# Will this change to a Trainium2 kernel pass its check?

The kernel runs 3 model parts in a row (switch, bloom560, glmedge) on the 8 cores of one Trainium2 chip. It is written with Tile and Bass and kept as a source tree under src/, which a build step joins into one file. The check builds it, runs it in the instruction-level simulator with the race detector on, and compares the outputs with a reference. The source before the change passes.

## The change

~~~diff
--- a/src/bloom/inputs.py
+++ b/src/bloom/inputs.py
@@ -3,11 +3,10 @@
 from src.common.linear import accumulate, evacuate
 from src.common.stream import Load, matrix
 BL_LOADS = [
-    Load("bl_wo", "sw.proj", matrix("bloom560_w_o"), 4, (0, 4)),
-    Load("bl_wo", "experts", matrix("bloom560_w_o"), 4, (4, 8)),
+    Load("bl_wo", "experts", matrix("bloom560_w_o"), 4),
     Load("bl_up", "experts", matrix("bloom560_w_up"), 2),
     Load("bl_down", "bl.qkv", matrix("bloom560_w_down"), 4, (0, 12)),
-    Load("bl_down", "bl.hot", matrix("bloom560_w_down"), 4, (12, 16)),
+    Load("bl_down", "bl.proj", matrix("bloom560_w_down"), 4, (12, 16)),
 ]
 def clear_folded(env, b):
     for key, slot in (("tail", "bl_tail"), ("ga", "bl_ga"), ("ba", "bl_ba")):
--- a/src/bloom/mlp.py
+++ b/src/bloom/mlp.py
@@ -64,7 +64,7 @@
 def odd_half(env, b, n):
     part = slice(n * 512, (n + 1) * 512)
     return b["link"].to_all(env.g["all"][:, part], b["y1"][0:HALF, part], [0, 1])
-def even_tokens(env, b):
+def even_tokens(env, b, home):
     for f in range(AHEAD, KF):
         up(env, b, f, of_both(b, False), lambda h: h[:, 2:4, :][:, ::-1, :])
         if f == AHEAD:
@@ -73,6 +73,7 @@
                 fold(env, i, "act")
     env.nc.scalar.preload_act_table_set(EXP_LN)
     b["link"].run(odd_half(env, b, 1))
+    b["link"].run(home())
     return sums(env, b, False, 0)
 def last_sums(env, b):
     sums(env, b, False, 1)()
--- a/src/bloom/output.py
+++ b/src/bloom/output.py
@@ -2,6 +2,10 @@
 from src.common.exchange import root_stores
 from src.common.kinds import P
 from src.common.order import by_place
+def clear(env, b, g):
+    g["y"] = env.sb("gl_y")
+    env.nc.gpsimd.memset(g["y"][:], 0.0)
+    env.nc.gpsimd.memset(b["every"][HALF:P, :, 512:1024], 0.0)
 def parts(env, b):
     (odd, _), (even, _) = by_place(env.outs[1], "i r d")
     return {"odd": (b["every"][0:HALF, :, :], b["y1"][0:HALF, :], odd)} | {
--- a/src/bloom/plan.py
+++ b/src/bloom/plan.py
@@ -38,6 +38,6 @@
     Slot("bl_theirs", (D,), "bl.hot", "gl.out"),
     Slot("bl_from", (D,), "bl.proj", "gl.out"),
     Slot("bl_y1", (D,), "bl.hot", "gl.out"),
-    Slot("bl_y1_every", (8, D), "bl.proj", "gl.out"),
+    Slot("bl_every", (8, D), "sw.combine", "gl.out"),
 ]
 
--- a/src/bloom/project.py
+++ b/src/bloom/project.py
@@ -4,8 +4,8 @@
 from src.common.kinds import ACT, ALU
 from src.common.linear import accumulate, halves, keep_warm
 def open_link(env, b, g):
-    b["pair"], b["from"], b["every"] = env.sb("bl_pair"), env.sb("bl_from"), env.sb("bl_y1_every")
-    env.nc.gpsimd.memset(b["every"][64:128, :, 512:1024], 0.0)
+    b["pair"], b["from"] = env.sb("bl_pair"), env.sb("bl_from")
+    g["all"], g["parts"] = env.sb("gl_all"), env.sb("gl_parts")
     b["link"] = Link(env, [b["pair"][:, 1].rearrange("p k t -> p (k t)"), b["from"][:], g["all"][:], g["parts"][:, :, :],
                            b["every"][:, :, :], g["y"][:, :, :]], 12, tied=False)
 def project_out(env, b):
--- a/src/bloom/qkv.py
+++ b/src/bloom/qkv.py
@@ -1,11 +1,12 @@
-from src.bloom.config import KQ
+from src.bloom.config import KQ, NEW
 from src.common.exchange import Link
 from src.common.kinds import F32, P
 from src.common.linear import evacuate, two_turns
 PARTS = ((0, 1), (1, 3), (3, 6))
 def open_share(env, t, b):
-    b["hall"], t["every"] = [env.sb(f"bl_hall{part}") for part in range(len(PARTS))], env.sb("sw_y0_every")
-    b["share"] = Link(env, [*(tile[:].rearrange("p r k t -> p r (k t)") for tile in b["hall"]), t["every"][:, :, :]],
+    b["hall"], b["every"] = [env.sb(f"bl_hall{part}") for part in range(len(PARTS))], env.sb("bl_every")
+    t["every"] = b["every"][:, :, 0:NEW]
+    b["share"] = Link(env, [*(tile[:].rearrange("p r k t -> p r (k t)") for tile in b["hall"]), t["every"]],
                       len(PARTS) + 1, stream="bloom")
 def share(env, t, b):
     link = b["share"]
@@ -13,7 +14,7 @@
                                 b["ht"][:, first:last, :].rearrange("p k t -> p (k t)"), "repeat", "R p x -> S p R x")
                  for tile, (first, last) in zip(b["hall"], PARTS)]:
         mark()
-    link.run(link.to_root(t["every"][:, :, :], t["y0"][:]))
+    link.run(link.to_root(t["every"], t["y0"][:]))
     link.close()
 class Projections:
     def __init__(self, env, b):
--- a/src/common/attention.py
+++ b/src/common/attention.py
@@ -87,7 +87,7 @@
         if step.finish:
             step.finish(self.bank)
             self.bank = None
-    def run(self, extra):
+    def run(self, extra, late=()):
         n, self.bank = len(self.units), None
         self.scores(0)
         for i in range(n + 5):
@@ -97,6 +97,8 @@
                 self.softmax(i)
             if i < len(extra):
                 extra[i]()
+            if n <= i < n + len(late):
+                late[i - n]()
             if n <= i < n + 3:
                 self.idle(2 if i == n else 1)
             if 3 <= i < n + 3:
--- a/src/common/exchange.py
+++ b/src/common/exchange.py
@@ -1,6 +1,7 @@
 from concourse.bass import Dst, RemoteDMATransfer, Src
 from src.common.kinds import GROUPS
 from src.common.routes import CROSSING, ENGINE_PAIRS, FAN_ENGINES, arms, engines_between, peer_of, rank_of, reach
+RING = 13
 class Link:
     def __init__(self, env, buffers, count=1, stream=None, tied=True):
         self.env = env
@@ -9,7 +10,6 @@
         self.cc = self.guard.__enter__()
         self.sems = list(self.cc.sems)
     def close(self):
-        assert not self.sems
         self.guard.__exit__(None, None, None)
     def take(self, count=1):
         taken, self.sems = self.sems[:count], self.sems[count:]
--- a/src/glm/inputs.py
+++ b/src/glm/inputs.py
@@ -1,9 +1,9 @@
 from src.common.stream import Load, matrix
 GL_LOADS = [
     Load("gl_gate", "bl.qkv", matrix("glmedge_w_gate"), 4),
-    Load("gl_up", "bl.proj", matrix("glmedge_w_up"), 4, (0, 12)),
+    Load("gl_up", "bl.proj", matrix("glmedge_w_up"), 4, (0, 8)),
+    Load("gl_up", "bl.hot", matrix("glmedge_w_up"), 4, (8, 16)),
     Load("gl_down", "bl.hot", matrix("glmedge_w_down"), 2, (0, 4)),
     Load("gl_down", "gl.hidden", matrix("glmedge_w_down"), 2, (4, 6)),
 ]
-GL_FIRST = [Load("gl_up", "bl.hot", matrix("glmedge_w_up"), 4, (12, 16))]
 
--- a/src/glm/output.py
+++ b/src/glm/output.py
@@ -2,9 +2,6 @@
 from src.common.kinds import ALU, F32, P
 from src.common.linear import accumulate
 from src.glm.config import OUT
-def clear(env, g):
-    g["all"], g["parts"], g["y"] = (env.sb(f"gl_{n}") for n in ("all", "parts", "y"))
-    env.nc.gpsimd.memset(g["y"][:], 0.0)
 def spread(env, b, g):
     return b["link"].broadcast(g["parts"][:], g["part"][:], "rearrange", "R p (S n) -> S p R n")
 def total(env, g):
--- a/src/glm/plan.py
+++ b/src/glm/plan.py
@@ -16,6 +16,6 @@
     Slot("gl_part", (D,), "gl.down", "gl.out"),
     Slot("gl_parts", (8, OUT), "bl.proj", "gl.out"),
     Slot("gl_sum", (OUT,), "gl.out", "gl.out"),
-    Slot("gl_y", (8, OUT), "bl.proj", "gl.out"),
+    Slot("gl_y", (8, OUT), "bl.attn", "gl.out"),
 ]
 
--- a/src/schedule.py
+++ b/src/schedule.py
@@ -28,7 +28,7 @@
          "bl.cold", "gl.hidden", "gl.down", "bl.last", "gl.out"]
 def run(tc, ins, outs):
     slots = COMMON_SLOTS + SW_SLOTS + BL_SLOTS + GL_SLOTS + attention_slots("sw") + attention_slots("bl")
-    env = Env(tc, ins, outs, slots, ORDER, sw_inputs.SW_LOADS + gl_inputs.GL_FIRST + bl_inputs.BL_LOADS + gl_inputs.GL_LOADS)
+    env = Env(tc, ins, outs, slots, ORDER, sw_inputs.SW_LOADS + bl_inputs.BL_LOADS + gl_inputs.GL_LOADS)
     with tc.manual_schedule():
         switch(env)
         bloom(env)
@@ -57,25 +57,23 @@
     bl_inputs.alibi(env, b)
     env.enter("sw.attn")
     t["v"] = env.sb("sw_v")
-    sw_attend.attend(env, t, sw_qkv.values(env, t))
+    sw_attend.attend(env, t, sw_qkv.values(env, t), sw_route.busiest(env, t))
     sw_attend.swap(env, t)
     env.enter("sw.proj")
+    sw_route.load_most(env, t)
     env.vec.turn(LATE, late, "v_late")
-    keep_warm(env, 3, "wide")
-    sw_route.busiest(env, t)
     sw_route.setup(env, t)
     keep_warm(env, 5)
     sw_project.project_out(env, t)
+    sw_combine.more_rounds(env, t)
     first = sw_experts.one_round(env, t, meanwhile=lambda: while_tokens_travel(env))
     env.enter("sw.combine")
-    sw_combine.more_rounds(env, t)
     bl_qkv.open_share(env, t, b)
-    keep_warm(env, 13, "wide")
+    keep_warm(env, 9, "wide")
     sw_combine.output(env, t, first, bl_norm.watch_first(env, t))
 def while_tokens_travel(env):
-    sw_route.turn_pickers(env, env.t)
     bl_inputs.load_rows(env, env.b)
-    keep_warm(env, 10)
+    keep_warm(env, 5)
     bl_inputs.fold(env, env.b)
 def bloom(env):
     t, b = env.t, env.b
@@ -90,23 +88,23 @@
     env.enter("bl.attn")
     bl_attend.open_swap(env, b)
     sw_combine.store(env, t)
+    bl_output.clear(env, b, env.g)
     bl_attend.attend(env, b, rest_of_v)
     bl_attend.swap(env, b)
+    env.enter("bl.proj")
+    bl_project.open_link(env, b, env.g)
     keep_warm(env, 12)
-    env.enter("bl.proj")
-    gl_output.clear(env, env.g)
-    bl_project.open_link(env, b, env.g)
     bl_project.project_out(env, b)
     env.enter("bl.hot")
     bl_mlp.odd_tokens(env, b)
     env.enter("bl.cold")
-    b["use"] = bl_mlp.even_tokens(env, b)
+    b["use"] = bl_mlp.even_tokens(env, b, lambda: bl_output.home(env, b, "odd"))
 def glm(env):
     b, g = env.b, env.g
     env.enter("gl.hidden")
     gl_prep.turn(env, g)
     b["use"]()
-    b["link"].run(bl_mlp.swap(b, False, 0), bl_output.home(env, b, "odd"))
+    b["link"].run(bl_mlp.swap(b, False, 0))
     gl_prep.scales(env, g)
     bl_output.store(env, b, "odd")
     gl_hidden.hidden(env, g)
--- a/src/switch/attend.py
+++ b/src/switch/attend.py
@@ -1,12 +1,12 @@
 import concourse.bass as bass
 from src.common.attention import Pipeline, Step, Unit
-from src.common.exchange import Link
+from src.common.exchange import RING, Link
 from src.common.kinds import P
 def prepare(env, t):
     t["mix_t"], t["mix_in"] = env.sb("sw_mix_t"), env.sb("sw_mix_in")
-    t["swap"] = Link(env, [t["mix_in"][:]])
+    t["swap"] = Link(env, [t["mix_in"][:]], RING)
     env.nc.gpsimd.memset(t["mix_t"][64:128, :, :], 0.0)
-def attend(env, t, extra):
+def attend(env, t, extra, late):
     nc = env.nc
     mix_t = t["mix_t"]
     def flip(i):
@@ -28,7 +28,7 @@
                     bias[:, first - P * i:first - P * i + 1024], 1024, head)
     steps = [Step([unit(i, head) for head in range(2 if i < 4 else 1)], flip(i), finish(i) if i % 4 == 3 else None)
              for i in range(8)]
-    Pipeline(env, "sw", steps).run(extra)
+    Pipeline(env, "sw", steps).run(extra, late)
 def swap(env, t):
     t["swap"].broadcast(t["mix_in"][:], t["mix_t"][:], "rearrange", "R p S t -> S p R t")()
     t["swap"].close()
--- a/src/switch/combine.py
+++ b/src/switch/combine.py
@@ -2,15 +2,16 @@
 from src.common.order import by_place
 from src.switch.config import ROUNDS, SLOTS
 from src.switch.experts import gather, one_round
-from src.switch.route import next_round
+from src.switch.route import to_round
 def more_rounds(env, t):
     with env.tc.If(t["most_here"] > SLOTS):
         for _ in range(ROUNDS - 1):
-            next_round(env, t)
+            to_round(env, t, 1)
             gather(env, t, t["x2"], *one_round(env, t))
+        to_round(env, t, 1 - ROUNDS)
 def output(env, t, first, then):
     t["y0"] = env.sb("sw_y0")
     gather(env, t, t["y0"], *first, then)
 def store(env, t):
-    root_stores(env, [(out, t["every"][part, :, :]) for out, part in by_place(env.outs[0], "i r d")])
+    root_stores(env, [(out, t["every"][part, :, :]) for out, part in by_place(env.outs[0], "r i d")])
 
--- a/src/switch/experts.py
+++ b/src/switch/experts.py
@@ -3,6 +3,7 @@
 from src.common.linear import accumulate, evacuate, halves
 from src.common.pipe import Job, Pipe
 from src.switch.config import D, EXPERTS, KD, KF, SLOTS, STACK
+from src.switch.route import turn_pickers
 COLS = EXPERTS * SLOTS
 HALF = SLOTS // STACK
 def dispatch(env, t):
@@ -70,6 +71,7 @@
     t["back"] = [env.sb(f"sw_back{j}") for j in range(STACK)]
     t["home"] = [env.sb(f"sw_home{j}" if meanwhile else f"sw_home_more{j}") for j in range(STACK)]
     dispatch(env, t)
+    turn_pickers(env, t)
     if meanwhile:
         env.w.open("experts", env.arrived(t["in"]))
         meanwhile()
--- a/src/switch/inputs.py
+++ b/src/switch/inputs.py
@@ -6,7 +6,7 @@
     Load("sw_gate", "start", matrix("switch_w_gate", 0), 2),
     Load("sw_up", "start", matrix("switch_w_up", 0), 2),
     Load("sw_down", "start", matrix("switch_w_down", 0), 3, (0, 6)),
-    Load("sw_down", "experts", matrix("switch_w_down", 0), 3, (6, 12)),
+    Load("sw_down", "sw.proj", matrix("switch_w_down", 0), 3, (6, 12)),
 ]
 def load_tokens(env, t):
     nc = env.nc
--- a/src/switch/plan.py
+++ b/src/switch/plan.py
@@ -30,17 +30,16 @@
     Slot("sw_h2", (D,), "sw.proj", "sw.combine"),
     Slot("sw_gates", (8, EXPERTS), "sw.norm", "sw.combine"),
     Slot("sw_gown", (EXPERTS,), "sw.norm", "sw.combine"),
-    Slot("sw_each", (EXPERTS,), "sw.proj", "sw.combine"),
-    Slot("sw_by_core", (16,), "sw.proj", "sw.combine"),
-    Slot("sw_mask", (8, EXPERTS), "sw.proj", "sw.combine"),
+    Slot("sw_each", (EXPERTS,), "sw.attn", "sw.combine"),
+    Slot("sw_by_core", (16,), "sw.attn", "sw.combine"),
+    Slot("sw_mask", (8, EXPERTS), "sw.attn", "sw.combine"),
     Slot("sw_mown", (EXPERTS,), "sw.proj", "sw.combine"),
-    Slot("sw_most", (2,), "sw.proj", "sw.combine", "f32"),
-    Slot("sw_rounds", (1,), "sw.proj", "sw.combine", "i32"),
+    Slot("sw_most", (2,), "sw.attn", "sw.combine", "f32"),
+    Slot("sw_rounds", (1,), "sw.attn", "sw.combine", "i32"),
     Slot("sw_pos", (EXPERTS,), "sw.proj", "sw.combine", "f32"),
     Slot("sw_pick", (SLOT_COLS,), "sw.proj", "sw.combine"),
     Slot("sw_gpick", (STACK, 128), "sw.proj", "sw.combine"),
     Slot("sw_gpick_t", (STACK, 128), "sw.proj", "sw.combine"),
-    Slot("sw_gpick_t_more", (STACK, 128), "sw.combine", "sw.combine"),
     Slot("sw_out", (8, KD * SLOTS), "sw.proj", "sw.combine"),
     Slot("sw_in", (8, KD * SLOTS), "sw.proj", "sw.combine"),
     Slot("sw_gate", (KD, F), "sw.norm", "sw.combine"),
@@ -50,8 +49,7 @@
     Slot("sw_act", (SLOT_COLS,), "sw.proj", "sw.combine", "f32", bufs=4),
     *(Slot(f"sw_back{j}", (D,), "sw.proj", "sw.combine") for j in range(STACK)),
     *(Slot(f"sw_home{j}", (D,), "sw.proj", "sw.combine") for j in range(STACK)),
-    *(Slot(f"sw_home_more{j}", (D,), "sw.combine", "sw.combine") for j in range(STACK)),
+    *(Slot(f"sw_home_more{j}", (D,), "sw.proj", "sw.proj") for j in range(STACK)),
     Slot("sw_y0", (D,), "sw.combine", "bl.attn"),
-    Slot("sw_y0_every", (8, D), "sw.combine", "bl.attn"),
 ]
 
--- a/src/switch/route.py
+++ b/src/switch/route.py
@@ -1,26 +1,27 @@
 from src.common.kinds import ALU, AX, BF16, F32, P, bcast
-from src.common.linear import keep_warm
 from src.switch.config import EXPERTS, SLOTS, STACK
 FAR = 4096.0
 def busiest(env, t):
     nc = env.nc
-    t["mask"], each, t["most"] = env.sb("sw_mask"), env.sb("sw_each"), env.sb("sw_most")
-    nc.vector.tensor_scalar(out=t["mask"][:], in0=t["gates"][:], scalar1=0.0, scalar2=None, op0=ALU.not_equal)
-    with nc.allow_low_precision("counts up to 8"):
-        nc.vector.reduce_sum(out=each[:], in_=t["mask"][:].rearrange("p n e -> p e n"), axis=AX.X)
-    ps = env.ps("low", [P, EXPERTS], F32)
-    nc.tensor.matmul(ps[:], lhsT=env.consts.block[:], rhs=each[:], start=True, stop=True)
-    keep_warm(env, 4, "wide")
-    nc.vector.reduce_max(out=t["most"][:, 0:1], in_=ps[:], axis=AX.X)
-    flat = env.sb("sw_by_core")
-    nc.vector.tensor_copy(out=flat[:, 0:1], in_=t["most"][:, 0:1])
-    row = env.ps("low", [P, P], F32)
-    nc.tensor.matmul(row[0:1, :], lhsT=flat[:, 0:1], rhs=env.consts.ident[:], start=True, stop=True)
-    keep_warm(env, 2, "wide")
-    nc.vector.reduce_max(out=t["most"][0:1, 1:2], in_=row[0:1, :], axis=AX.X)
-    t["rounds"] = env.sb("sw_rounds")
-    nc.vector.tensor_copy(out=t["rounds"][0:1, :], in_=t["most"][0:1, 1:2])
-    t["most_here"] = nc.values_load(t["rounds"][0:1, 0:1], min_val=0, max_val=P)
+    t["mask"], t["each"], t["most"], t["flat"], t["rounds"] = (
+        env.sb("sw_" + n) for n in ("mask", "each", "most", "by_core", "rounds"))
+    def mask():
+        nc.vector.tensor_scalar(out=t["mask"][:], in0=t["gates"][:], scalar1=0.0, scalar2=None, op0=ALU.not_equal)
+        with nc.allow_low_precision("counts up to 8"):
+            nc.vector.reduce_sum(out=t["each"][:], in_=t["mask"][:].rearrange("p n e -> p e n"), axis=AX.X)
+    def by_core():
+        ps = env.ps("mid", [P, EXPERTS], F32)
+        nc.tensor.matmul(ps[:], lhsT=env.consts.block[:], rhs=t["each"][:], start=True, stop=True)
+        nc.vector.reduce_max(out=t["most"][:, 0:1], in_=ps[:], axis=AX.X)
+        nc.vector.tensor_copy(out=t["flat"][:, 0:1], in_=t["most"][:, 0:1])
+    def most():
+        row = env.ps("mid", [P, P], F32)
+        nc.tensor.matmul(row[0:1, :], lhsT=t["flat"][:, 0:1], rhs=env.consts.ident[:], start=True, stop=True)
+        nc.vector.reduce_max(out=t["most"][0:1, 1:2], in_=row[0:1, :], axis=AX.X)
+        nc.vector.tensor_copy(out=t["rounds"][0:1, :], in_=t["most"][0:1, 1:2])
+    return [mask, by_core, most]
+def load_most(env, t):
+    t["most_here"] = env.nc.values_load(t["rounds"][0:1, 0:1], min_val=0, max_val=P)
 def places(env, t):
     nc = env.nc
     t["mown"], t["pos"] = env.sb("sw_mown"), env.sb("sw_pos")
@@ -39,8 +40,8 @@
         out=gpick[:].rearrange("p j (e c) -> p e j c", e=EXPERTS),
         in0=pick[:].rearrange("p (e j c) -> p e j c", e=EXPERTS, j=STACK),
         in1=t["gown"][:].unsqueeze(2).unsqueeze(3).broadcast_to([P, EXPERTS, STACK, SLOTS // STACK]), op=ALU.mult)
-def turn_pickers(env, t, more=""):
-    t["gpick_t"] = env.sb("sw_gpick_t" + more)
+def turn_pickers(env, t):
+    t["gpick_t"] = env.sb("sw_gpick_t")
     flipped = env.ps("low", [P, STACK, P], BF16)
     for j in range(STACK):
         env.nc.tensor.transpose(flipped[:, j, :], t["gpick"][:, j, :], env.consts.ident[:])
@@ -50,8 +51,7 @@
     for n in ("pick", "gpick"):
         t[n] = env.sb("sw_" + n)
     pickers(env, t)
-def next_round(env, t):
-    env.nc.vector.tensor_scalar(out=t["pos"][:], in0=t["pos"][:], scalar1=-float(SLOTS), scalar2=None, op0=ALU.add)
+def to_round(env, t, step):
+    env.nc.vector.tensor_scalar(out=t["pos"][:], in0=t["pos"][:], scalar1=-float(SLOTS) * step, scalar2=None, op0=ALU.add)
     pickers(env, t)
-    turn_pickers(env, t, "_more")
 
~~~

## Review

The diff merges sw_y0_every and bl_y1_every into one tile, bl_every, and swaps "i r d" for "r i d" in the store of src/switch/combine.py. Which lines of src/ write, clear, read or reorder this tile, and where are by_place, root_stores and to_root defined and called?

~~~text
$ grep -rnE 'every|by_place|root_stores|to_root|gl_y|g\["y"\]|"bl_y1"|\["y1"\]' src
src/bloom/output.py:2:from src.common.exchange import root_stores
src/bloom/output.py:4:from src.common.order import by_place
src/bloom/output.py:6:    (odd, _), (even, _) = by_place(env.outs[1], "i r d")
src/bloom/output.py:7:    return {"odd": (b["every"][0:HALF, :, :], b["y1"][0:HALF, :], odd)} | {
src/bloom/output.py:8:        n: (b["every"][HALF:P, :, cols], b["y1"][HALF:P, cols], even[:, :, cols])
src/bloom/output.py:11:    every, mine, _ = parts(env, b)[part]
src/bloom/output.py:12:    return b["link"].to_root(every, mine)
src/bloom/output.py:14:    every, _, out = parts(env, b)[part]
src/bloom/output.py:15:    root_stores(env, [(out, every)])
src/bloom/output.py:22:    b["link"].run(b["link"].to_root(g["y"][:, :, :], g["sum"][:]), home(env, b, 1))
src/bloom/output.py:23:    every, _, out = parts(env, b)[1]
src/bloom/output.py:24:    env.nc.scalar.dma_start(out=out, in_=every)
src/bloom/output.py:25:    env.nc.sync.dma_start(out=env.outs[2][:, :].rearrange("t (r n) -> t r n", r=8), in_=g["y"][:, :, :])
src/bloom/mlp.py:35:    return env.nc.vector.tensor_tensor(out=b["y1"][own, part], in0=b["x2"][own, part], in1=b["from"][own, part], op=ALU.add)
src/bloom/mlp.py:37:    b["hid"], b["theirs"], b["y1"], b["turn"] = env.sb("bl_hid"), env.sb("bl_theirs"), env.sb("bl_y1"), 0
src/bloom/mlp.py:66:    return b["link"].to_all(env.g["all"][:, part], b["y1"][0:HALF, part], [0, 1])
src/bloom/project.py:7:    b["pair"], b["from"], b["every"] = env.sb("bl_pair"), env.sb("bl_from"), env.sb("bl_y1_every")
src/bloom/project.py:8:    env.nc.gpsimd.memset(b["every"][64:128, :, 512:1024], 0.0)
src/bloom/project.py:10:                           b["every"][:, :, :], g["y"][:, :, :]], 12, tied=False)
src/bloom/plan.py:40:    Slot("bl_y1", (D,), "bl.hot", "gl.out"),
src/bloom/plan.py:41:    Slot("bl_y1_every", (8, D), "bl.proj", "gl.out"),
src/bloom/qkv.py:7:    b["hall"], t["every"] = [env.sb(f"bl_hall{part}") for part in range(len(PARTS))], env.sb("sw_y0_every")
src/bloom/qkv.py:8:    b["share"] = Link(env, [*(tile[:].rearrange("p r k t -> p r (k t)") for tile in b["hall"]), t["every"][:, :, :]],
src/bloom/qkv.py:16:    link.run(link.to_root(t["every"][:, :, :], t["y0"][:]))
src/switch/plan.py:55:    Slot("sw_y0_every", (8, D), "sw.combine", "bl.attn"),
src/switch/combine.py:1:from src.common.exchange import root_stores
src/switch/combine.py:2:from src.common.order import by_place
src/switch/combine.py:15:    root_stores(env, [(out, t["every"][part, :, :]) for out, part in by_place(env.outs[0], "i r d")])
src/common/order.py:4:def by_place(out, dims):
src/common/exchange.py:42:    def to_root(self, every, mine):
src/common/exchange.py:46:            self.cc.remote_dma(every[:, rank_of(arm), :], mine, remote_sem=sem, pid=root.pnc, routing_id=root.rid,
src/common/exchange.py:49:                self.cc.wait_inc(sem, sum(engines_between(r, 0) for r in range(8)), acquire=[every])
src/common/exchange.py:51:def root_stores(env, stores):
src/glm/output.py:6:    g["all"], g["parts"], g["y"] = (env.sb(f"gl_{n}") for n in ("all", "parts", "y"))
src/glm/output.py:7:    env.nc.gpsimd.memset(g["y"][:], 0.0)
src/glm/plan.py:19:    Slot("gl_y", (8, OUT), "bl.proj", "gl.out"),
~~~

The grep showed to_root at src/common/exchange.py line 42, with acquire=[every] in its wait at line 49, and root_stores at line 51; by_place is at src/common/order.py line 4. From the diff's dropped assert and count RING: how does Link take semaphores, which core and partitions does to_root fill, and what does root_stores issue on which queues?

~~~text
$ cat -n src/common/exchange.py | sed -n '1,80p'
1	from concourse.bass import Dst, RemoteDMATransfer, Src
2	from src.common.kinds import GROUPS
3	from src.common.routes import CROSSING, ENGINE_PAIRS, FAN_ENGINES, arms, engines_between, peer_of, rank_of, reach
4	class Link:
5	    def __init__(self, env, buffers, count=1, stream=None, tied=True):
6	        self.env = env
7	        self.guard = env.tc.collective(replica_groups=GROUPS, shared_outs=buffers, sems=count, stream=stream,
8	                                       alternate_barrier_sems=not tied)
9	        self.cc = self.guard.__enter__()
10	        self.sems = list(self.cc.sems)
11	    def close(self):
12	        assert not self.sems
13	        self.guard.__exit__(None, None, None)
14	    def take(self, count=1):
15	        taken, self.sems = self.sems[:count], self.sems[count:]
16	        assert len(taken) == count, "open the link with more semaphores"
17	        return taken
18	    def broadcast(self, dst, src, kind, pattern):
19	        (sem,) = self.take()
20	        count = self.cc.remote_dma_broadcast_einops(dst, src, remote_sem=sem, **{kind: pattern})
21	        return lambda: self.cc.wait_inc(sem, count, acquire=[dst])
22	    def run(self, *steps):
23	        for arm in arms(self.env):
24	            for send, _ in steps:
25	                send(arm)
26	        for _, mark in steps:
27	            mark()
28	    def to_peer(self, dst, src):
29	        (sem,) = self.take()
30	        def send(arm):
31	            peer, mask = peer_of(arm)
32	            self.cc.remote_dma(dst, src, remote_sem=sem, pid=peer.pnc, routing_id=peer.rid, dma_engine_mask=mask)
33	        return send, lambda: self.cc.wait_inc(sem, 16, acquire=[dst])
34	    def to_all(self, dst, src, senders):
35	        (sem,) = self.take()
36	        rows = src.shape[0]
37	        def send(arm):
38	            if rank_of(arm) in senders:
39	                first = senders.index(rank_of(arm)) * rows
40	                self.cc.remote_dma_fused(fan_out(arm, sem, dst[first:first + rows], src))
41	        return send, lambda: self.cc.wait_inc(sem, len(senders) * FAN_ENGINES, acquire=[dst])
42	    def to_root(self, every, mine):
43	        (sem,) = self.take()
44	        def send(arm):
45	            root, mask = reach(arm, 0)
46	            self.cc.remote_dma(every[:, rank_of(arm), :], mine, remote_sem=sem, pid=root.pnc, routing_id=root.rid,
47	                               dma_engine_mask=mask)
48	            if not rank_of(arm):
49	                self.cc.wait_inc(sem, sum(engines_between(r, 0) for r in range(8)), acquire=[every])
50	        return send, lambda: None
51	def root_stores(env, stores):
52	    for arm in arms(env):
53	        if not rank_of(arm):
54	            for out, src in stores:
55	                env.nc.gpsimd.dma_start(out=out, in_=src)
56	def fan_out(arm, recv, slot, src):
57	    near, far = ([pair for pair in ENGINE_PAIRS if bool(pair & CROSSING) == crosses] for crosses in (False, True))
58	    sends = []
59	    for to in range(8):
60	        core, _ = reach(arm, to)
61	        mask = (near if to // 4 == rank_of(arm) // 4 else far).pop()
62	        sends.append(RemoteDMATransfer(srcs=[Src(src)], dma_engine_mask=mask,
63	                                       dsts=[Dst(slot, rid=core.rid, pnc=core.pnc, write_sem=recv.sem)]))
64	    return sends
~~~

The grep showed by_place called on outs[0] in src/switch/combine.py line 15 and on outs[1] in src/bloom/output.py line 6. The diff changes the dims string of the first from "i r d" to "r i d". What views does by_place give, and in which axis order do they pair with the tile's partition, rank and column axes?

~~~text
$ cat -n src/common/order.py | sed -n '1,30p'
1	from concourse import mybir
2	from src.common.kinds import P
3	PLACES = ((1, slice(0, P // 2)), (0, slice(P // 2, P)))
4	def by_place(out, dims):
5	    by_parity = out[:, :].rearrange(f"(r i two) d -> two {dims}", r=8, two=2)
6	    return [(by_parity[parity], part) for parity, part in PLACES]
7	def after(env, late, early, sync=True, why="order by hand"):
8	    late = late if isinstance(getattr(late, "ins", ()), tuple) else late.ins
9	    kind = mybir.DependencyClass.Sync if sync else mybir.DependencyClass.NoSync
10	    env.tc.add_manual_dep(late, early.ins.name, mybir.DependencyInfo(kind, mybir.DependencyReason.DATA), reason=why)
~~~

The lines answered: by_place gives a [64, 8, d] view for "i r d", matching tile[part, :, :] in axis order, and "r i d" gives [8, 64, d]; root_stores passes both to gpsimd.dma_start unchanged (exchange.py line 55). From that pair: does the library compare the shapes of out and in_ in a DMA, and where?

~~~text
$ grep -rnE 'def dma_start|def _?dma_|assert.*(out|dst)\w*\.shape.*==|(out|dst|in_|src)\w*\.shape *!=|shape mismatch|same shape|Shape mismatch|shapes must' lib/concourse
(library or docs, not printed)
~~~

The Link lines showed that the semaphores come from tc.collective through cc.sems, with count 13 in the diff's RING but one take by swap in src/switch/attend.py. From that call: where does the library define collective, its sems, shared_outs and barrier alternation?

~~~text
$ grep -rnE 'def collective|alternate_barrier_sems|shared_outs|class .*Collective|sem_ring|_sem_pool|num_sems|collective_sems|next_sem' lib/concourse
(library or docs, not printed)
~~~

The first grep did not show a DMA shape comparison (78 hits, 40 printed, dma_start's definition absent). The second pointed to TileCollectiveContext in lib/concourse/tile.py from line 603, with shared semantics at 619. From the diff's RING and dropped assert: how are semaphores shared or rotated among links, and what does entry wait for?

~~~text
$ cat -n lib/concourse/tile.py | sed -n '603,682p'
(library or docs, not printed)
~~~

The Link constructor was seen to pass the kind of sharing to tc.collective, and root_stores hands dma_start two views of unlike order. From that pair: where is dma_start defined or bound in the library, and what does it say of differing shapes between out and in_?

~~~text
$ grep -rnE 'dma_start\(.*(self|\*,)|def dma_start|dma_start.*(shape|element)|DMA.*(shapes|same number of elements|element count)|dma.*(shapes|num_elements|balance)' lib/concourse/bass_rust.pyi
grep: lib/concourse/bass_rust.pyi: No such file or directory
~~~

The last pattern gave nothing: no file of that name exists. The collective docstring showed a ready signal waiting, among other things, until its own slots have counted every arrival already declared for them, save settled ones, so spare RING slots likely add only waits. For the "r i d" view: where is dma_start declared in lib/concourse?

~~~text
$ grep -rnE 'def dma_start\(|def dma_start$|InstDMA\w*\(.*:|[Dd][Mm][Aa].{0,60}(unequal|mismatch|differing shape|same shape|same number of elem|shapes (differ|match))' lib/concourse
(library or docs, not printed)
~~~

Nothing printed so far settled whether a DMA with out [8, 64, d] and in_ [64, 8, d] is accepted. From the changed dims string in src/switch/combine.py: what do the documents under docs say about shapes or element order of the two sides of dma_start?

~~~text
$ grep -rnE 'dma_start.*shape|[Dd][Mm][Aa].*(same shape|shapes|element count|number of elements|element order|flatten)|(same shape|shapes|element count).*[Dd][Mm][Aa]' docs
(library or docs, not printed)
~~~

The docs hits did not speak of unlike shapes. The library grep pointed to lib/concourse/bass_primitives_rust.pyi line 401 for dma_start. From that declaration: does its text refuse out and in_ of different shapes, or describe how elements are paired?

~~~text
$ cat -n lib/concourse/bass_primitives_rust.pyi | sed -n '395,465p'
(library or docs, not printed)
~~~

The declaration at lines 401-415 gave only parameters, so whether unlike shapes are refused stays undecided. Earlier greps named InstDMACopy in mybir.pyi and, apart from it, the simulator file lib/concourse/bass_interp.py. From those names: does the simulator compare shapes of the two sides of a copy, or reshape one to the other?

~~~text
$ grep -rnE 'InstDMACopy|reshape\((out|dst|self\.\w+|tuple\(out)\w*\.shape|balance|num_elements\(?\)? *[!=]=|\.size *[!=]= *\w+\.size|def .*[dD][mM][aA]_?[cC]opy' lib/concourse/bass_interp.py
(library or docs, not printed)
~~~

That grep did not show a shape comparison or reshape in the simulator, so refusal stays open. From root_stores' dma_start, the diff's NEW and HALF, and the env.sb slots it moves: do passing DMAs in src/ pair unlike shapes, how wide is NEW, where is HALF bound, and which lines clear tiles?

~~~text
$ grep -rnE 'dma_start\(|def sb\b|NEW\b|HALF\b.*=|import.*HALF|gpsimd\.memset|^D = |D, .* = ' src
src/bloom/norm.py:1:from src.bloom.config import EPS, KD, KQ, NEW
src/bloom/norm.py:29:    t["row"].centred(xh[:, 0:NEW], t["y0"][:])
src/bloom/norm.py:32:    flipped = [turn_blocks(env, bank, xh[:, k:NEW], KQ // 2, KQ, env.consts.natural) for bank, k in (("mid", 0), ("low", KQ // 2))]
src/bloom/config.py:1:D = 1024
src/bloom/config.py:3:NEW = 768
src/bloom/config.py:4:KQ = NEW // 128
src/bloom/config.py:5:TAIL = (D - NEW) // KQ
src/bloom/output.py:1:from src.bloom.mlp import HALF, finish
src/bloom/output.py:24:    env.nc.scalar.dma_start(out=out, in_=every)
src/bloom/output.py:25:    env.nc.sync.dma_start(out=env.outs[2][:, :].rearrange("t (r n) -> t r n", r=8), in_=g["y"][:, :, :])
src/bloom/inputs.py:1:from src.bloom.config import D, KQ, MASKED, NEW, SPAN, TAIL
src/bloom/inputs.py:15:        env.nc.gpsimd.memset(b[key][:], 0.0)
src/bloom/inputs.py:19:        src, run, left = ins[name], KQ * width, (D - NEW - TAIL * KQ) * width
src/bloom/inputs.py:21:        dmas.append((second[0:TAIL, 0:run], rows(src, NEW * width, [[run, TAIL], [1, run]])))
src/bloom/inputs.py:22:        dmas.append((second[TAIL:TAIL + 1, 0:left], rows(src, NEW * width + TAIL * run, [[run, 1], [1, left]])))
src/bloom/inputs.py:59:    nc.gpsimd.dma_start(out=raw[:], in_=rows(ins["bloom560_slope"], 0, [[0, P], [1, 2]]))
src/bloom/mlp.py:8:HALF = P // 2
src/bloom/mlp.py:13:    env.nc.scalar.activation(out=blocks(b["hid"][:, f, :].rearrange("p (a t) -> p a t", t=HALF)), in_=bank[:],
src/bloom/project.py:8:    env.nc.gpsimd.memset(b["every"][64:128, :, 512:1024], 0.0)
src/switch/experts.py:7:HALF = SLOTS // STACK
src/switch/experts.py:77:    assert HALF == 16
src/switch/config.py:2:D = 768
src/switch/inputs.py:16:        nc.sync.dma_start(out=t["x"][:, i:i + 2, :], in_=x[:, i:i + 2, :])
src/switch/inputs.py:20:        env.nc.scalar.dma_start(out=t["g_a"][:], in_=env.ins["switch_g_a"][:].rearrange("(p k) -> p k", p=P))
src/switch/inputs.py:28:    nc.sync.dma_start(out=t["bias_a"][:], in_=rows(bias, env.half * ROW, [[1, P], [1, BIAS_A]]))
src/switch/inputs.py:29:    nc.sync.dma_start(out=t["bias_b"][:], in_=rows(bias, 2 * ROW + 512 - env.half * 512, [[1, P], [1, BIAS_B]]))
src/switch/inputs.py:36:            nc.sync.dma_start(out=tile[part, :], in_=src)
src/switch/project.py:5:HALF = D // 2
src/switch/attend.py:8:    env.nc.gpsimd.memset(t["mix_t"][64:128, :, :], 0.0)
src/common/stream.py:28:                self.env.nc.sync.dma_start(out=dst, in_=src).then_inc(sem, 16)
src/common/consts.py:22:        nc.gpsimd.memset(tile[:], keep)
src/common/consts.py:29:        nc.gpsimd.memset(tile[:], 0.0)
src/common/consts.py:42:        nc.gpsimd.memset(block[:], 1.0)
src/common/env.py:31:    def sb(self, name):
src/common/attention.py:22:    def sb(self, name):
src/common/exchange.py:55:                env.nc.gpsimd.dma_start(out=out, in_=src)
src/glm/config.py:1:D = 2048
src/glm/output.py:7:    env.nc.gpsimd.memset(g["y"][:], 0.0)
src/glm/plan.py:2:from src.glm.config import D, FC, HALF_D, KD, KF, OUT
src/glm/hidden.py:5:HALF = FC // 2
(42 lines in all)
~~~

The lines gave NEW = 768 (src/bloom/config.py 3) and HALF = P // 2 (src/bloom/mlp.py 8); they did not settle whether unlike DMA shapes are accepted. Placement, the late attention steps and RING's semaphores stay open. Does the changed store of outs[0] give wrong values, as the axis orders indicate?

## Verdict

1. The change joins sw_y0_every and bl_y1_every into bl_every, moves links, clears and loads, and in src/switch/combine.py gives by_place "r i d" where it gave "i r d".
2. src/common/order.py 4-6 splits the out rows as (r i two) and pairs each parity with half of the partitions. "i r d" gives a [64, 8, d] view, "r i d" gives [8, 64, d].
3. to_root (src/common/exchange.py 46) writes every[:, rank, :], so the tile's axes are partition, rank, column. The slice t["every"][part, :, :] is [64, 8, 768] with NEW = 768. src/bloom/output.py 6-8 pairs the same layout with "i r d".
4. root_stores (line 55) passes both views to dma_start unchanged. The element counts agree, but if the elements are paired in order, source row (i=0, r=1) lands at output (r=0, i=1) and token rows are permuted. This risk weighs most and fires as wrong values. A shape check that refuses it was not found in the lines read; the declaration has no text on it, so refusal stays open and weighs less.
5. The new clear of columns 512:1024 on the upper half overlaps the store's columns 512:768. In the diff it is issued after the store, so it likely waits for it; open, since the tracking was not read.
6. Spare RING slots: lib/concourse/tile.py describes waits on the slots taken, likely harmless; open.
7. SBUF placement, PSUM "mid" in the late steps and the weight load order were not read; open.

Forecast: wrong values.

## The check

~~~text
tile_stack_switch_bloom560_glmedge.py: 43 modules, 1692 lines
Relative error of output 0 in the simulator: 1.401e+00
Relative error of output 1 in the simulator: 6.661e-03
Relative error of output 2 in the simulator: 7.617e-03
E   AssertionError: relative error 1.401375e+00 > 2e-2 in output 0
E   assert 1.4013745833730689 < 0.02
1 failed
~~~

## Finding the cause

The run showed output 0 with relative error 1.401e+00, while outputs 1 and 2 are at 6.661e-03 and 7.617e-03, so the copy was accepted and the loss is confined to output 0. Does restoring the axis order "i r d" in store bring output 0 under 2e-2?

The message names output 0 alone, with relative error 1.401375e+00 against 2e-2; outputs 1 and 2 are within it, and an error near the square root of two likely points to unrelated rows rather than small damage. The change set it off in src/switch/combine.py, in store, where by_place(env.outs[0], "i r d") became "r i d". by_place (src/common/order.py 4-6) then yields output views [8, 64, 768], while the slice t["every"][part, :, :] is [64, 8, 768] as filled by to_root (src/common/exchange.py 46: every[:, rank, :]). root_stores (line 55) copies one to the other, the build accepts the unlike shapes, and the equal element counts are likely paired in order. If so, source row (i, r) is number 8i + r and lands at output (r', i') with 64r' + i' = 8i + r, and token rows are permuted.

~~~diff
--- a/src/switch/combine.py
+++ b/src/switch/combine.py
@@ -13,5 +13,5 @@
     t["y0"] = env.sb("sw_y0")
     gather(env, t, t["y0"], *first, then)
 def store(env, t):
-    root_stores(env, [(out, t["every"][part, :, :]) for out, part in by_place(env.outs[0], "r i d")])
+    root_stores(env, [(out, t["every"][part, :, :]) for out, part in by_place(env.outs[0], "i r d")])
 
~~~

The check likely passes: with the output view [64, 8, 768] matching the tile slice axis by axis, each token row goes to its own place and output 0 falls below 2e-2. Outputs 1 and 2 likely keep their errors of 6.661e-03 and 7.617e-03.

~~~text
tile_stack_switch_bloom560_glmedge.py: 43 modules, 1692 lines
Relative error of output 0 in the simulator: 3.939e-03
Relative error of output 1 in the simulator: 6.661e-03
Relative error of output 2 in the simulator: 7.617e-03
1 passed
~~~

## Why

In src/switch/combine.py, store called by_place on outs[0] with "r i d" in place of "i r d". By src/common/order.py lines 4-6 each output view became [8, 64, 768], while the slice t["every"][part, :, :] was [64, 8, 768]: partition, rank, column, as to_root fills it (src/common/exchange.py line 46). root_stores (line 55) passed both to gpsimd.dma_start, and the run went through to the comparison. Output 0 then had relative error 1.401e+00; restoring "i r d" alone brought it to 3.939e-03, with outputs 1 and 2 unchanged. The runs isolate the string but do not show how the copy paired the elements; a permutation of token rows is likely. To carry away: for the stores of outs[0] through by_place from a partition, rank, column tile, "i r d" held and "r i d" failed.

Read before the verdict: src/common/exchange.py:1-80, src/common/order.py:1-30, lib/concourse/tile.py:603-682, lib/concourse/bass_primitives_rust.pyi:395-465.
